# Will this change to a Trainium2 kernel pass its check?

The kernel runs 3 model parts in a row (mamba780, stable3, mt5d) on the 8 cores of one Trainium2 chip. It is written with Tile and Bass and kept as a source tree under src/, which a build step joins into one file. The check builds it, runs it in the instruction-level simulator with the race detector on, and compares the outputs with a reference. The source before the change passes.

## The change

~~~diff
--- a/src/common/exchange.py
+++ b/src/common/exchange.py
@@ -4,20 +4,24 @@
     def __init__(self, k, stack, shapes):
         inbox, outbox = k.arena.frame("inbox"), k.fixed
         self.k = k
-        self.got = {n: inbox.tile("in_" + n, [s[0], CORES, *s[1:]], d) for n, (s, d) in shapes.items()}
-        self.mine = {n: outbox.tile("out_" + n, list(s), d) for n, (s, d) in shapes.items()}
+        self.mine = {n: outbox.tile("out_" + n, list(s), d) for n, (s, d, _) in shapes.items()}
+        self.got = {n: inbox.tile("in_" + n, list(s) if trade else [s[0], CORES, *s[1:]], d) for n, (s, d, trade) in shapes.items()}
         self.cc = stack.enter_context(k.tc.collective(replica_groups=GROUP, shared_outs=[t[:] for t in self.got.values()], sems=len(shapes) + 1))
         *sems, self.local = self.cc.sems
         self.sem = dict(zip(shapes, sems))
         self.sent = 0
-    def gather(self, name):
+    def _send(self, name, **pattern):
         mine, got = self.mine[name], self.got[name]
-        free = " ".join("abcd"[: len(mine.shape) - 1])
-        n = self.cc.remote_dma_broadcast_einops(got[:], mine[:], remote_sem=self.sem[name], local_sem=self.local,
-                                                repeat=f"R p {free} -> S p R {free}")
+        n = self.cc.remote_dma_broadcast_einops(got[:], mine[:], remote_sem=self.sem[name], local_sem=self.local, **pattern)
         self.sent += self.k.nc.gpsimd.remote_dma_broadcast_local_sem_inc
         self.cc.wait_inc(self.sem[name], n, acquire=[got[:]])
         return got
+    def gather(self, name):
+        free = " ".join("abcd"[: len(self.mine[name].shape) - 1])
+        return self._send(name, repeat=f"R p {free} -> S p R {free}")
+    def trade(self, name):
+        free = " ".join("abcd"[: len(self.mine[name].shape) - 2])
+        return self._send(name, rearrange=f"R p S {free} -> S p R {free}")
     def finish(self):
         self.cc.wait_inc(self.local, self.sent, acquire_for_writing=[t[:] for t in self.mine.values()], block_collective=True)
 
--- a/src/common/kern.py
+++ b/src/common/kern.py
@@ -1,9 +1,11 @@
 from src.common.arena import Arena
+from src.common.stream import Stream
 class Kern:
     def __init__(self, tc, ins, outs, stack):
         self.tc, self.nc, self.ins, self.outs = tc, tc.nc, ins, outs
         self.arena = Arena(tc, stack)
         self.pid = tc.nc.partition_id()
+        self.stream = Stream(self)
         self.fixed = self.arena.frame("fixed")
     def bank(self, number, name, shape, dtype):
         return self.arena.bank(number, name, shape, dtype)
--- /dev/null
+++ b/src/common/stream.py
@@ -0,0 +1,14 @@
+from concourse import mybir
+WAIT = mybir.DependencyInfo(mybir.DependencyClass.Sync, mybir.DependencyReason.DATA)
+class Stream:
+    def __init__(self, k):
+        self.k, self.gate = k, None
+    def load(self, dst, src):
+        ins = self.k.nc.sync.dma_start(out=dst, in_=src)
+        if self.gate is not None:
+            self.k.tc.add_manual_dep(ins.ins, self.gate.ins.name, WAIT, reason="the stream pauses for an exchange")
+            self.gate = None
+        return ins
+    def hold(self, ins):
+        self.gate = ins
+
--- a/src/main.py
+++ b/src/main.py
@@ -2,12 +2,13 @@
 from src.common.kern import Kern
 from src.schedule import run
 ALL = ("core_a", "core_b", "hbm")
-BY_COLUMN = ("mamba780_w_z", "mamba780_w_dt", "mamba780_w_o", "stable3_w_q", "stable3_w_k", "stable3_w_v", "mt5d_w_gate", "mt5d_w_up")
+BY_COLUMN = ("mamba780_w_z", "mamba780_w_dt", "stable3_w_q", "stable3_w_k", "stable3_w_v", "mt5d_w_gate", "mt5d_w_up")
 BY_ENTRY = ("mamba780_dt_bias", "mamba780_a_log", "mamba780_skip", "mamba780_g_o")
 BY_HEAD = ("stable3_k_past", "stable3_v_past")
 def input_shard_spec():
     spec = {name: (None, ALL) for name in BY_COLUMN}
     spec |= {name: (ALL,) for name in BY_ENTRY}
+    spec["mamba780_w_o"] = (ALL, None)
     return spec | {name: (None, ALL, None, None) for name in BY_HEAD}
 def tile_stack_mamba780_stable3_mt5d_kernel(tc, ins, outs):
     with ExitStack() as stack:
--- a/src/mamba780/config.py
+++ b/src/mamba780/config.py
@@ -12,5 +12,6 @@
 EPS = 1e-5
 COLS = D // 8
 CUT = 64
+MIX = COLS // 2 + 1
 MSG = COLS // 2 + 4
 
--- a/src/mamba780/conv.py
+++ b/src/mamba780/conv.py
@@ -1,6 +1,6 @@
 from src.common.pe import chain
 from src.common.types import F4, FN, OP, P
-from src.mamba780.config import T, TAPS
+from src.mamba780.config import NCH, T, TAPS
 def silu2(k, out, x, th):
     k.nc.scalar.activation(th, x, FN.Tanh, scale=0.5)
     k.nc.vector.scalar_tensor_tensor(out, th, 1.0, x, OP.add, OP.mult)
@@ -12,4 +12,6 @@
     silu2(k, m.uS[:, part, :], ps[:], m.th[:, part, :])
 def gate(k, m):
     silu2(k, m.zS[:], m.z[:], m.zth[:])
+    for i in range(NCH):
+        k.nc.gpsimd.tensor_scalar(m.zG[:, i, :], m.zS[:, i, :], m.g_o_col[:, i : i + 1], None, OP.mult)
 
--- a/src/mamba780/load.py
+++ b/src/mamba780/load.py
@@ -3,15 +3,15 @@
 from src.common.types import BF, P
 from src.mamba780.config import KT, NCH, NU, OWN, TAPS, WIDE
 def load_x(k, m):
-    k.nc.sync.dma_start(out=m.x[:], in_=k.ins["mamba780_x"][:, :])
+    k.stream.load(m.x[:], k.ins["mamba780_x"][:, :])
 def load_weights(k, m):
-    nc, ins = k.nc, k.ins
-    nc.sync.dma_start(out=m.w_dt[:], in_=ins["mamba780_w_dt"].rearrange("(p j) n -> p j n", j=KT))
+    load, ins = k.stream.load, k.ins
+    load(m.w_dt[:], ins["mamba780_w_dt"].rearrange("(p j) n -> p j n", j=KT))
     wu = ins["mamba780_w_u"].rearrange("(p j) n -> p j n", j=KT)
-    nc.sync.dma_start(out=m.w_u[:, :, OWN:], in_=wu[:, :, WIDE:])
-    nc.sync.dma_start(out=m.w_u[:, :, 0:OWN], in_=wu[:, :, bass.ds(k.pid * OWN, OWN)])
-    nc.sync.dma_start(out=m.w_z[:], in_=ins["mamba780_w_z"].rearrange("(p j) n -> p j n", j=KT))
-    nc.sync.dma_start(out=m.w_o[:], in_=ins["mamba780_w_o"].rearrange("(c p) n -> p c n", p=P))
+    load(m.w_u[:, :, OWN:], wu[:, :, WIDE:])
+    load(m.w_u[:, :, 0:OWN], wu[:, :, bass.ds(k.pid * OWN, OWN)])
+    load(m.w_z[:], ins["mamba780_w_z"].rearrange("(p j) n -> p j n", j=KT))
+    load(m.w_o[:], ins["mamba780_w_o"].rearrange("(c p) n -> p c n", p=P))
 def load_small(k, m):
     act, ins, w = k.nc.scalar, k.ins, m.work
     m.g_a = w.tile("g_a", [P, KT], BF)
@@ -21,7 +21,7 @@
     m.taps = w.tile("taps", [TAPS, NU * P], BF)
     act.dma_start(out=m.taps[:, OWN:], in_=ins["mamba780_taps"][:, WIDE:])
     act.dma_start(out=m.taps[:, 0:OWN], in_=ins["mamba780_taps"][:, bass.ds(k.pid * OWN, OWN)])
-    m.skip = row_to_all(k, w, "skip", ins["mamba780_skip"], BF, queue=act)
+    m.skip = row_to_all(k, w, "skip", ins["mamba780_skip"], BF)
     m.g_o = w.tile("g_o", [NCH, P], BF)
-    act.dma_start(out=m.g_o[:], in_=ins["mamba780_g_o"].rearrange("(c p) -> c p", p=P))
+    k.nc.gpsimd.dma_start(out=m.g_o[:], in_=ins["mamba780_g_o"].rearrange("(c p) -> c p", p=P))
 
--- a/src/mamba780/mix.py
+++ b/src/mamba780/mix.py
@@ -1,6 +1,6 @@
 from src.common.pe import chain, flip
-from src.common.types import BF, F4, FN, OP, P
-from src.mamba780.config import HE, NCH, OWN, OWN_HEADS, T
+from src.common.types import BF, CORES, F4, FN, OP, P
+from src.mamba780.config import COLS, HE, NCH, OWN_HEADS, T
 def link(k, m):
     ps = k.bank(1, "link_ps", [P, T], F4)
     k.nc.tensor.matmul(ps[:], lhsT=m.uS[:, NCH, :], rhs=m.uS[:, NCH + 1, :], start=True, stop=True)
@@ -13,21 +13,24 @@
     m.val = m.work.tile("val", [T, OWN_HEADS, HE], BF)
     k.nc.vector.tensor_tensor(m.val[:], vt[:].rearrange("t c (b e) -> t (c b) e", e=HE), m.dt_half[:].unsqueeze(2).to_broadcast([T, OWN_HEADS, HE]), OP.mult)
 def mix(k, m, msg):
-    nc, w = k.nc, m.work
+    nc = k.nc
     pm = k.bank(2, "mix_ps", [P, NCH, T], F4)
     for i in range(NCH):
         for b in range(2):
             h = 2 * i + b
             nc.tensor.matmul(pm[b * HE : (b + 1) * HE, i, :], lhsT=m.val[:, h, :], rhs=m.faded[:, h, :], start=True, stop=False)
         nc.tensor.matmul(pm[:, i, :], lhsT=m.diag_skip[:, i, :], rhs=m.uS[:, i, :], start=False, stop=True)
-    mix_bf = w.tile("mix_bf", [P, NCH, T], BF)
-    nc.vector.scalar_tensor_tensor(mix_bf[:], pm[:], 0.5, m.zS[:], OP.mult, OP.mult)
-    sq = w.tile("mix_sq", [P, NCH, T], BF)
-    nc.scalar.activation(sq[:], mix_bf[:], FN.Square)
+    nc.vector.scalar_tensor_tensor(m.mixG[:], pm[:], 0.5, m.zG[:], OP.mult, OP.mult)
+    nc.vector.scalar_tensor_tensor(m.mix[:], pm[:], 0.5, m.zS[:], OP.mult, OP.mult)
+    sq = m.work.tile("mix_sq", [P, NCH, T], BF)
+    nc.scalar.activation(sq[:], m.mix[:], FN.Square)
+    for g in range(4):
+        ps = k.bank((0, 1, 5, 7)[g], f"part_ps{g}", [T, 2, COLS], F4)
+        cols = slice(2 * g * COLS, (2 * g + 2) * COLS)
+        chain(nc, ps[:].rearrange("t a n -> t (a n)"), ((m.mixG[:, i, :], m.w_o[:, i, cols]) for i in range(NCH)))
+        out = msg[:, 2 * g : 2 * g + 2, 0 : COLS // 2].bitcast(BF)
+        (nc.scalar.copy if g % 2 else nc.vector.tensor_copy)(out, ps[:])
     ss = k.bank(3, "mix_ss", [T, 1], F4)
     chain(nc, ss[:], ((sq[:, i, :], k.consts.ones[:, 0:1]) for i in range(NCH)))
-    out = msg[:, 0 : OWN // 2].bitcast(BF).rearrange("p (c t) -> p c t", t=T)
-    for i in range(NCH):
-        nc.vector.tensor_scalar(out[:, i, :], mix_bf[:, i, :], m.g_o_col[:, i : i + 1], None, OP.mult)
-    nc.vector.tensor_copy(msg[:, OWN // 2 :], ss[:])
+    nc.vector.tensor_copy(msg[:, :, COLS // 2], ss[:].to_broadcast([T, CORES]))
 
--- a/src/mamba780/out.py
+++ b/src/mamba780/out.py
@@ -2,15 +2,14 @@
 from src.common.norms import rsqrt_mean
 from src.common.pe import chain
 from src.common.types import AX, BF, CORES, F4, FN, OP
-from src.mamba780.config import COLS, CUT, EPS, NCH, OWN, T, WIDE
-def out(k, m, every, msg):
+from src.mamba780.config import COLS, CUT, EPS, T, WIDE
+def out(k, m, got, msg):
     nc, w = k.nc, m.work
     ss = w.tile("mix_total", [T, 1], F4)
-    nc.vector.tensor_reduce(ss[:], every[:, :, OWN // 2 :].rearrange("p r one -> p (r one)"), AX.X, OP.add)
+    first = nc.vector.tensor_reduce(ss[:], got[:, :, COLS // 2], AX.X, OP.add)
     rstd = rsqrt_mean(k, w, "mix", ss[:], WIDE, EPS)
     py = k.bank(2, "y0_ps", [T, COLS], F4)
-    blocks = [(r, i) for r in range(CORES) for i in range(NCH)]
-    chain(nc, py[:], ((every[:, r, i * T // 2 : (i + 1) * T // 2].bitcast(BF), m.w_o[:, b, :]) for b, (r, i) in enumerate(blocks)))
+    chain(nc, py[:], ((k.consts.ident[:], got[:, r, 0 : COLS // 2].bitcast(BF)) for r in range(CORES)))
     y = msg[:, 0 : COLS // 2].bitcast(BF)
     junk = w.tile("y0_junk", [T, COLS], BF)
     for i, (at, n) in enumerate(((0, CUT), (CUT, COLS - CUT))):
@@ -18,4 +17,5 @@
         nc.vector.scalar_tensor_tensor(y[:, part], py[:, part], rstd[:], m.x[:, bass.ds(k.pid * COLS + at, n)], OP.mult, OP.add,
                                        accum_out=msg[:, COLS // 2 + i : COLS // 2 + i + 1])
         nc.scalar.activation(junk[:, part], y[:, part], FN.Square, accum_out=msg[:, COLS // 2 + 2 + i : COLS // 2 + 3 + i])
+    return first
 
--- a/src/mamba780/plan.py
+++ b/src/mamba780/plan.py
@@ -1,5 +1,5 @@
 from src.common.types import BF, F4, P
-from src.mamba780.config import COLS, D, KT, NCH, NU, OWN, OWN_HEADS, T, TAPS, WIDE
+from src.mamba780.config import D, KT, NCH, NU, OWN, OWN_HEADS, T, TAPS
 class Mamba:
     pass
 def plan(k):
@@ -16,10 +16,13 @@
     m.th = f.tile("conv_th", [P, NU, T], F4)
     m.zth = f.tile("gate_th", [P, NCH, T], F4)
     m.x = b.tile("x", [T, D], BF)
-    m.w_o = b.tile("w_o", [P, WIDE // P, COLS], BF)
+    m.w_o = b.tile("w_o", [P, NCH, D], BF)
     m.uS = b.tile("uS", [P, NU, T], BF)
     m.zS = b.tile("zS", [P, NCH, T], F4)
     m.fade = b.tile("fade", [P, OWN_HEADS, T], BF)
+    m.zG = b.tile("zG", [P, NCH, T], F4)
+    m.mix = b.tile("mix_bf", [P, NCH, T], BF)
+    m.mixG = b.tile("mix_g", [P, NCH, T], BF)
     m.faded = b.tile("faded", [P, OWN_HEADS, T], BF)
     m.diag_skip = b.tile("diag_skip", [P, NCH, P], BF)
     return m
--- a/src/mamba780/project.py
+++ b/src/mamba780/project.py
@@ -10,8 +10,9 @@
         chain(k.nc, ps[:, n, :], ((m.w_u[:, j, i * P : (i + 1) * P], m.hT[:, j, :]) for j in range(KT)))
     part = slice(blocks[0], blocks[-1] + 1)
     copy(m.uT[:, part, TAPS - 1 :], ps[:])
-def project_z(k, m):
-    m.z = k.bank(6, "z_ps", [P, NCH, T], F4)
-    for i in range(NCH):
+def project_z(k, m, blocks):
+    if 0 in blocks:
+        m.z = k.bank(6, "z_ps", [P, NCH, T], F4)
+    for i in blocks:
         chain(k.nc, m.z[:, i, :], ((m.w_z[:, j, i * P : (i + 1) * P], m.hT[:, j, :]) for j in range(KT)))
 
--- a/src/mt5d/load.py
+++ b/src/mt5d/load.py
@@ -7,10 +7,9 @@
     for i, name in enumerate(("g_a", "g_c", "g_m")):
         k.nc.gpsimd.dma_start(out=d.gains[i * NK : (i + 1) * NK, :], in_=k.ins["mt5d_" + name].rearrange("(j p) -> j p", p=P))
 def load_weights(k, d, parts):
-    nc, ins = k.nc, k.ins
     heads = bass.ds(d.mine * P, P)
     def rows(tile, name, cols=slice(None)):
-        nc.sync.dma_start(out=tile[:], in_=ins["mt5d_" + name].rearrange("(j p) n -> p j n", p=P)[:, :, cols])
+        k.stream.load(tile[:], k.ins["mt5d_" + name].rearrange("(j p) n -> p j n", p=P)[:, :, cols])
     for tile, name in parts:
         rows(tile, name, heads if tile.shape[2] == P else slice(None))
 def gain_columns(k, d):
--- a/src/schedule.py
+++ b/src/schedule.py
@@ -1,7 +1,7 @@
 from src.common.consts import Consts
 from src.common.exchange import Exchange
 from src.common.tables import LOGS, TANH, switch
-from src.common.types import BF, ENG, F4, P
+from src.common.types import BF, CORES, ENG, F4, P
 from src.mamba780 import config as mc
 from src.mamba780 import conv, decay, mix, norm, out, project, small
 from src.mamba780 import load as m_load
@@ -18,47 +18,47 @@
 from src.stable3 import plan as s_plan
 from src.stable3 import project as s_project
 MESSAGES = {
-    "mix": ((mc.T, mc.OWN // 2 + 1), F4),
-    "y0": ((mc.T, mc.MSG), F4),
-    "heads": ((sc.E, sc.OWN_HEADS, sc.B), BF),
-    "y1a": ((P, sc.B), BF),
-    "y1r": ((sc.B, sc.COLS_R), BF),
-    "self": ((P, dc.B), BF),
-    "cross": ((P, dc.B), BF),
-    "hidden": ((P, dc.NH * dc.B), BF),
-    "y2": ((dc.B, P), BF),
+    "mix": ((mc.T, CORES, mc.MIX), F4, True),
+    "y0": ((mc.T, mc.MSG), F4, False),
+    "heads": ((sc.E, sc.OWN_HEADS, sc.B), BF, False),
+    "y1a": ((P, sc.B), BF, False),
+    "y1r": ((sc.B, sc.COLS_R), BF, False),
+    "self": ((P, dc.B), BF, False),
+    "cross": ((P, dc.B), BF, False),
+    "hidden": ((P, dc.NH * dc.B), BF, False),
+    "y2": ((dc.B, P), BF, False),
 }
 def run(k, stack):
     k.x = x = Exchange(k, stack, MESSAGES)
     stack.enter_context(k.tc.manual_schedule(engines={ENG.PE, ENG.DVE, ENG.Activation, ENG.SP}))
     m, s = m_plan(k), s_plan.plan(k)
+    switch(k, LOGS)
     m_load.load_x(k, m)
     m_load.load_small(k, m)
-    switch(k, LOGS)
     m_load.load_weights(k, m)
-    s_load.load_weights(k, s)
+    s_load.load_weights(k, s, 0)
     k.consts = Consts(k)
     decay.triangles(k, m)
     s_load.load_small(k, s)
+    fold.gains(k, s)
     mamba(k, m, x)
-    s_plan.plan_cache(k, s)
-    s_load.load_keys(k, s)
     fold.bias(k, s, 0)
     fold.fold(k, s, 0)
-    out.out(k, m, x.got["mix"], x.mine["y0"])
+    k.stream.hold(out.out(k, m, x.got["mix"], x.mine["y0"]))
+    s_load.load_weights(k, s, 1)
     y0 = x.gather("y0")
+    s_plan.plan_cache(k, s)
     s_plan.plan_vals(k, s, 5)
-    s_load.load_vals(k, s, 0)
     fold.bias(k, s, 1)
     fold.fold(k, s, 1)
     stable(k, s, x, y0)
     decoder(k, s, x)
     x.finish()
 def mamba(k, m, x):
+    norm.norm(k, m)
+    project.project_dt(k, m)
     small.columns(k, m)
-    norm.norm(k, m)
     small.diagonals(k, m)
-    project.project_dt(k, m)
     decay.steps(k, m)
     k.nc.vector.memset(m.uT[:, :, 0 : mc.TAPS - 1], 0.0)
     project.project_u(k, m, (3, 4), 1, k.nc.scalar.copy)
@@ -66,32 +66,37 @@
     conv.conv(k, m, (3, 4), 3)
     mix.link(k, m)
     project.project_u(k, m, (0, 1, 2), 2, k.nc.vector.tensor_copy)
+    project.project_z(k, m, (0,))
     conv.conv(k, m, (0, 1, 2), 4)
-    project.project_z(k, m)
+    project.project_z(k, m, (1, 2))
+    conv.gate(k, m)
     mix.values(k, m)
-    conv.gate(k, m)
     switch(k, LOGS)
     mix.mix(k, m, x.mine["mix"])
-    x.gather("mix")
+    x.trade("mix")
 def stable(k, s, x, y0):
-    fold.bias(k, s, 2)
-    fold.fold(k, s, 2)
     s_norm.weights(k, s)
     soft.masks(k, s)
     scores.prepare(k, s)
-    keys.turn_keys(k, s, range(0, 12))
-    s_norm.norm(k, s, y0)
+    k.stream.hold(s_norm.norm(k, s, y0))
+    s_load.load_weights(k, s, 2)
+    s_load.load_keys(k, s)
+    s_load.load_vals(k, s, 0)
     s_norm.rows(k, s, y0)
     s_project.project(k, s, 0)
     s_project.rotate(k, s, 0)
     s_project.project(k, s, 1)
     scores.queries(k, s)
-    s_project.project(k, s, 2)
+    fold.bias(k, s, 2)
+    fold.fold(k, s, 2)
     s_project.rotate(k, s, 1)
     s_project.new_scores(k, s)
+    keys.turn_keys(k, s, range(0, scores.PER))
+    s_project.project(k, s, 2)
     s_plan.plan_late(k, s)
     for g in range(scores.BANKS):
-        keys.turn_keys(k, s, range(max(12, g * scores.PER), (g + 1) * scores.PER))
+        if g:
+            keys.turn_keys(k, s, range(g * scores.PER, (g + 1) * scores.PER), (6, 7, 3, 4))
         scores.scores(k, s, g)
     s_plan.plan_vals(k, s, 3)
     s_load.load_vals(k, s, 5)
--- a/src/stable3/fold.py
+++ b/src/stable3/fold.py
@@ -1,5 +1,5 @@
 from src.common.pe import chain
-from src.common.types import F4, OP, P
+from src.common.types import F4, FN, OP, P
 from src.stable3.config import B, NA, NB, OWN
 def blocks(s, i):
     return [s.wA[:, i, j, :] for j in range(NA)] + [s.wB[:, i, j, :] for j in range(NB)]
@@ -8,10 +8,14 @@
     every = blocks(s, i) + [s.wC[:, i, j, :] for j in range(NA)]
     chain(k.nc, ps[:], ((s.bias[:, c : c + 1].to_broadcast([P, B]), w) for c, w in enumerate(every)))
     k.nc.scalar.copy(s.bw[:, i, :], ps[:])
+def gains(k, s):
+    s.gain_f = k.fixed.tile("s_gain_f", [P, NA + NB + NA], F4)
+    k.nc.gpsimd.tensor_copy(s.gain_f[:], s.gain[:])
 def fold(k, s, i):
+    nc, gain = k.nc, s.gain_f
     for c, w in enumerate(blocks(s, i)):
-        k.nc.vector.tensor_scalar(w, w, s.gain[:, c : c + 1], None, OP.mult)
+        nc.scalar.activation(w, w, FN.Copy, scale=gain[:, c : c + 1])
         if c < NA:
             at = NA + NB + c
-            k.nc.vector.scalar_tensor_tensor(w, s.wC[:, i, c, :], s.gain[:, at : at + 1], w, OP.mult, OP.add)
+            nc.vector.scalar_tensor_tensor(w, s.wC[:, i, c, :], gain[:, at : at + 1], w, OP.mult, OP.add)
 
--- a/src/stable3/keys.py
+++ b/src/stable3/keys.py
@@ -4,9 +4,9 @@
 PER = KEY_CHUNK // 2
 def turned(s, i):
     return s.keys[i // PER][:].rearrange("p (a c n) -> p a c n", a=PER, c=BLOCKS)[:, i % PER, :, :]
-def turn_keys(k, s, pairs):
+def turn_keys(k, s, pairs, banks=(6, 7)):
     for i in pairs:
-        ps = k.bank(6 + i % 2, f"kT_ps{i}", [P, BLOCKS, P], BF)
+        ps = k.bank(banks[i % len(banks)], f"kT_ps{i}", [P, BLOCKS, P], BF)
         pair = turned(s, i)
         for c in range(BLOCKS):
             flip(k, ps[:, c, :], pair[:, c, :])
--- a/src/stable3/load.py
+++ b/src/stable3/load.py
@@ -15,25 +15,23 @@
     s.bias, s.gain = cols
     s.cos = row_to_all(k, f, "cos", ins["stable3_cos"][0, :], BF, rows=B)
     s.sin = row_to_all(k, f, "sin", ins["stable3_sin"][0, :], BF, rows=B)
-def load_weights(k, s):
-    nc, ins = k.nc, k.ins
-    for i, name in enumerate("qkv"):
-        w = ins["stable3_w_" + name]
-        nc.sync.dma_start(out=s.wA[:, i, :, :], in_=w[0:START_B, :].rearrange("(p s) n -> p s n", s=NA))
-        nc.sync.dma_start(out=s.wB[:, i, :, :], in_=w[START_B:START_C, :].rearrange("(p s) n -> p s n", s=NB))
-        nc.sync.dma_start(out=s.wC[:, i, :, :], in_=w[START_C:D, :].rearrange("(p s) n -> p s n", s=NA))
+def load_weights(k, s, i):
+    w = k.ins["stable3_w_" + "qkv"[i]]
+    k.stream.load(s.wA[:, i, :, :], w[0:START_B, :].rearrange("(p s) n -> p s n", s=NA))
+    k.stream.load(s.wB[:, i, :, :], w[START_B:START_C, :].rearrange("(p s) n -> p s n", s=NB))
+    k.stream.load(s.wC[:, i, :, :], w[START_C:D, :].rearrange("(p s) n -> p s n", s=NA))
 def load_keys(k, s):
     src = k.ins["stable3_k_past"].rearrange("b h (sh sl) e -> (h sh) b (sl e)", sl=SLO)
     for i, t in enumerate(s.keys):
         b = i * KEY_CHUNK
-        k.nc.sync.dma_start(out=t[:].rearrange("p (b n) -> p b n", b=KEY_CHUNK), in_=src[:, b : b + KEY_CHUNK, :])
+        k.stream.load(t[:].rearrange("p (b n) -> p b n", b=KEY_CHUNK), src[:, b : b + KEY_CHUNK, :])
 def load_vals(k, s, first):
     src = k.ins["stable3_v_past"].rearrange("(g a) h (sh sl) e -> (a h sh) g (sl e)", a=TWO, sl=VLO)
     for i in range(first, len(s.vals)):
         t, g = s.vals[i], i * VAL_CHUNK
-        k.nc.sync.dma_start(out=t[:, 0 : VAL_CHUNK * VLO * E].rearrange("p (g n) -> p g n", g=VAL_CHUNK), in_=src[:, g : g + VAL_CHUNK, :])
+        k.stream.load(t[:, 0 : VAL_CHUNK * VLO * E].rearrange("p (g n) -> p g n", g=VAL_CHUNK), src[:, g : g + VAL_CHUNK, :])
 def load_out(k, s, which):
     w = k.ins["stable3_w_o"].rearrange("(h e) n -> e h n", e=E)
     first, n, at = {"a": (k.pid * COLS_A, COLS_A, 0), "r": (k.pid * COLS_R + START_R, COLS_R, COLS_A)}[which]
-    k.nc.sync.dma_start(out=s.w_o[:, :, at : at + n], in_=w[:, :, bass.ds(first, n)])
+    k.stream.load(s.w_o[:, :, at : at + n], w[:, :, bass.ds(first, n)])
 
--- a/src/stable3/norm.py
+++ b/src/stable3/norm.py
@@ -12,7 +12,7 @@
     nc, w = k.nc, s.work
     sums = y0[:, :, COLS // 2 :].rearrange("t r (c a) -> t r c a", a=2)
     part = w.tile("s_parts", [T, CORES, 2, 2], F4)
-    nc.vector.tensor_tensor(part[:], sums, s.counts[:], OP.mult)
+    first = nc.vector.tensor_tensor(part[:], sums, s.counts[:], OP.mult)
     mean = w.tile("s_mean", [T, 2], F4)
     nc.vector.tensor_reduce(mean[:], part[:].rearrange("t r c a -> t c r a"), AX.XY, OP.add)
     sq = w.tile("s_sq", [T, 1], F4)
@@ -29,6 +29,7 @@
         for i in range(4):
             flip(k, ps[:, i, :], split[4 * g + i])
         (nc.scalar.copy if g == 1 else nc.vector.tensor_copy)(s.xT[:, 4 * g : 4 * g + 4, :], ps[:, :, FIRST:])
+    return first
 def rows(k, s, y0):
     nc = k.nc
     rows = y0[:, :, 0 : COLS // 2].bitcast(BF)
--- a/src/stable3/scores.py
+++ b/src/stable3/scores.py
@@ -32,13 +32,13 @@
             u0, n = todo[mine[0]][1], len(mine)
             nc.tensor.matmul(ps[:, j, u0 * OWN_HEADS : (u0 + n) * OWN_HEADS], lhsT=kT[:, c, :],
                              rhs=s.q[:, mine[0] : mine[0] + n, :, i], start=False, stop=j == PER - 1 and c == BLOCKS - 1)
-    half = PER // 2
-    nc.vector.tensor_copy(s.s_sb[:, g * PER : g * PER + half, :], ps[:, 0:half, :])
-    nc.scalar.copy(s.s_sb[:, g * PER + half : (g + 1) * PER, :], ps[:, half:, :])
+    (nc.scalar.copy if g == 1 else nc.vector.tensor_copy)(s.s_sb[:, g * PER : (g + 1) * PER, :], ps[:])
 def by_sequence(k, s):
-    s.t = k.bank(2, "t_ps", [B, OWN_HEADS, SLO, SHI], F4)
+    s.t = []
     cols = s.s_sb[:].rearrange("p a (x l h) -> p (a x) l h", l=SLO, h=OWN_HEADS)
     for h in range(OWN_HEADS):
+        ps = k.bank((2, 3, 4, 6)[h], f"t_ps{h}", [B, SLO, P], F4)
         for sl in range(SLO):
-            k.nc.tensor.matmul(s.t[:, h, sl, :], lhsT=cols[:, :, sl, h], rhs=k.consts.ident_f[:, h * SHI : (h + 1) * SHI], start=True, stop=True)
+            k.nc.tensor.transpose(ps[:, sl, :], cols[:, :, sl, h], k.consts.ident_f[:])
+        s.t.append(ps[:, :, h * SHI : (h + 1) * SHI])
 
--- a/src/stable3/soft.py
+++ b/src/stable3/soft.py
@@ -5,27 +5,21 @@
 def soft(k, s):
     nc, w = k.nc, s.late
     col = [B, OWN_HEADS]
-    top = w.tile("s_top", col, F4)
-    nc.vector.tensor_reduce(top[:], s.t[:].rearrange("b h l x -> b h (l x)"), AX.X, OP.max)
-    nc.vector.tensor_tensor(top[:], top[:], s.s_new[:], OP.max)
-    low = w.tile("s_low", col, F4)
-    nc.vector.tensor_scalar(low[:], top[:], -SCALE, None, OP.mult)
-    gap = w.tile("s_gap", col, F4)
+    top, low, gap, total, fresh, inv = (w.tile("s_" + n, col, F4) for n in ("top", "low", "gap", "sum", "fresh", "inv"))
+    prob = w.tile("s_prob", [B, OWN_HEADS, SLO, SHI], F4)
+    for h in range(OWN_HEADS):
+        one = slice(h, h + 1)
+        nc.vector.tensor_reduce(top[:, one], s.t[h], AX.XY, OP.max)
+        nc.vector.tensor_tensor(top[:, one], top[:, one], s.s_new[:, one], OP.max)
+        nc.vector.tensor_scalar(low[:, one], top[:, one], -SCALE, None, OP.mult)
+        nc.scalar.activation(prob[:, h, :, :], s.t[h], FN.Exp, bias=low[:, one], scale=SCALE, accum_out=total[:, one])
     nc.vector.tensor_tensor(gap[:], s.s_new[:], top[:], OP.subtract)
-    prob = w.tile("s_prob", [B, OWN_HEADS, SLO * SHI], F4)
-    total = w.tile("s_sum", col, F4)
-    for h in range(OWN_HEADS):
-        nc.scalar.activation(prob[:, h, :], s.t[:, h, :, :].rearrange("b l x -> b (l x)"), FN.Exp, bias=low[:, h : h + 1], scale=SCALE, accum_out=total[:, h : h + 1])
-    fresh = w.tile("s_fresh", col, F4)
     nc.scalar.activation(fresh[:], gap[:], FN.Exp, scale=SCALE)
     nc.vector.tensor_tensor(total[:], total[:], fresh[:], OP.add)
-    inv = w.tile("s_inv", col, F4)
     nc.vector.reciprocal(inv[:], total[:])
-    s.fresh = w.tile("s_fresh_normed", col, F4)
-    nc.vector.tensor_tensor(s.fresh[:], fresh[:], inv[:], OP.mult)
     normed = w.tile("s_normed", [B, VLO, OWN_HEADS, VHI], BF)
     for h in range(OWN_HEADS):
-        src = prob[:, h, :].rearrange("b (l v two) -> b two l v", l=SLO, two=2)
+        src = prob[:, h, :, :].rearrange("b l (v two) -> b two l v", two=2)
         dst = normed[:, :, h, :].rearrange("b (two l) v -> b two l v", two=2)
         if h % 2:
             nc.scalar.activation(dst, src, FN.Copy, scale=inv[:, h : h + 1])
@@ -35,13 +29,12 @@
     for a in range(TWO):
         for sl in range(VLO):
             flip(k, ps[a * 64 : a * 64 + 64, sl, :, :].rearrange("p g a -> p (g a)"), normed[:, sl, :, :].rearrange("b h x -> b (h x)"))
+    s.fresh = w.tile("s_fresh_normed", col, F4)
+    nc.vector.tensor_tensor(s.fresh[:], fresh[:], inv[:], OP.mult)
+    pT = w.tile("pT", [P, TWO, VLO, G], BF)
+    nc.vector.tensor_copy(pT[:].rearrange("p a l g -> p l g a"), ps[:])
     for n in range(TWO * OWN_HEADS):
-        a = n // OWN_HEADS
-        mask = s.p_mask[:, n : n + 1]
-        if n % 2:
-            nc.scalar.activation(s.p[:, n, :, :], ps[:, :, :, a], FN.Copy, scale=mask)
-        else:
-            nc.vector.tensor_scalar(s.p[:, n, :, :], ps[:, :, :, a], mask, None, OP.mult)
+        nc.vector.tensor_scalar(s.p[:, n, :, :], pT[:, n // OWN_HEADS, :, :], s.p_mask[:, n : n + 1], None, OP.mult)
 def masks(k, s):
     s.p_mask = k.fixed.tile("p_mask", [P, TWO * OWN_HEADS], F4)
     t = s.p_mask[:]
~~~

## Review

The diff moves memory, the order of loads and the PSUM banks in src/schedule.py. This look reads lines 30 to 109 of the schedule before the change: which calls of plan and load stand around the changed lines, and what comes after the scores?

~~~text
$ cat -n src/schedule.py | sed -n '30,109p'
30	}
31	def run(k, stack):
32	    k.x = x = Exchange(k, stack, MESSAGES)
33	    stack.enter_context(k.tc.manual_schedule(engines={ENG.PE, ENG.DVE, ENG.Activation, ENG.SP}))
34	    m, s = m_plan(k), s_plan.plan(k)
35	    m_load.load_x(k, m)
36	    m_load.load_small(k, m)
37	    switch(k, LOGS)
38	    m_load.load_weights(k, m)
39	    s_load.load_weights(k, s)
40	    k.consts = Consts(k)
41	    decay.triangles(k, m)
42	    s_load.load_small(k, s)
43	    mamba(k, m, x)
44	    s_plan.plan_cache(k, s)
45	    s_load.load_keys(k, s)
46	    fold.bias(k, s, 0)
47	    fold.fold(k, s, 0)
48	    out.out(k, m, x.got["mix"], x.mine["y0"])
49	    y0 = x.gather("y0")
50	    s_plan.plan_vals(k, s, 5)
51	    s_load.load_vals(k, s, 0)
52	    fold.bias(k, s, 1)
53	    fold.fold(k, s, 1)
54	    stable(k, s, x, y0)
55	    decoder(k, s, x)
56	    x.finish()
57	def mamba(k, m, x):
58	    small.columns(k, m)
59	    norm.norm(k, m)
60	    small.diagonals(k, m)
61	    project.project_dt(k, m)
62	    decay.steps(k, m)
63	    k.nc.vector.memset(m.uT[:, :, 0 : mc.TAPS - 1], 0.0)
64	    project.project_u(k, m, (3, 4), 1, k.nc.scalar.copy)
65	    decay.fade(k, m)
66	    conv.conv(k, m, (3, 4), 3)
67	    mix.link(k, m)
68	    project.project_u(k, m, (0, 1, 2), 2, k.nc.vector.tensor_copy)
69	    conv.conv(k, m, (0, 1, 2), 4)
70	    project.project_z(k, m)
71	    mix.values(k, m)
72	    conv.gate(k, m)
73	    switch(k, LOGS)
74	    mix.mix(k, m, x.mine["mix"])
75	    x.gather("mix")
76	def stable(k, s, x, y0):
77	    fold.bias(k, s, 2)
78	    fold.fold(k, s, 2)
79	    s_norm.weights(k, s)
80	    soft.masks(k, s)
81	    scores.prepare(k, s)
82	    keys.turn_keys(k, s, range(0, 12))
83	    s_norm.norm(k, s, y0)
84	    s_norm.rows(k, s, y0)
85	    s_project.project(k, s, 0)
86	    s_project.rotate(k, s, 0)
87	    s_project.project(k, s, 1)
88	    scores.queries(k, s)
89	    s_project.project(k, s, 2)
90	    s_project.rotate(k, s, 1)
91	    s_project.new_scores(k, s)
92	    s_plan.plan_late(k, s)
93	    for g in range(scores.BANKS):
94	        keys.turn_keys(k, s, range(max(12, g * scores.PER), (g + 1) * scores.PER))
95	        scores.scores(k, s, g)
96	    s_plan.plan_vals(k, s, 3)
97	    s_load.load_vals(k, s, 5)
98	    s_load.load_out(k, s, "a")
99	    scores.by_sequence(k, s)
100	    soft.soft(k, s)
101	    values.new_values(k, s)
102	    values.pads(k, s)
103	    values.values(k, s, x.mine["heads"][:])
104	def decoder(k, s, x):
105	    d = d_plan.plan(k)
106	    d_load.load_small(k, d)
107	    d_load.load_weights(k, d, ((d.w_q, "w_q"), (d.w_k, "w_k"), (d.w_v, "w_v"), (d.mem, "mem"), (d.w_ck, "w_ck"), (d.w_cv, "w_cv")))
108	    d_load.load_weights(k, d, ((d.w_o, "w_o"), (d.w_cq, "w_cq"), (d.w_co, "w_co")))
109	    s_load.load_out(k, s, "r")
~~~

The schedule shows plan_cache, plan_vals and plan_late placed between engine work, and the diff moves plan_cache past the y0 gather. This look opens the plan of stable3, named by the s_plan calls in src/schedule.py: where do the keys, vals and late tiles lie?

~~~text
$ cat -n src/stable3/plan.py | sed -n '1,70p'
1	from src.common.types import BF, F4, P
2	from src.mamba780.config import T
3	from src.stable3.config import B, COLS_A, COLS_R, D, E, G, HEADS, KEY_CHUNK, NA, NB, OWN, OWN_HEADS, PAD, PAIRS, SLO, TWO, UNITS, VAL_CHUNK, VLO
4	EARLY = 44_416
5	class Stable:
6	    pass
7	def plan(k):
8	    s = Stable()
9	    proj, early = k.arena.frame("proj"), k.arena.frame("vals", skip=EARLY)
10	    s.work = early
11	    s.wA = proj.tile("wA", [P, 3, NA, OWN], BF)
12	    s.wB = proj.tile("wB", [P, 3, NB, OWN], BF)
13	    s.wC = proj.tile("wC", [P, 3, NA, OWN], BF)
14	    s.bw = k.fixed.tile("s_bw", [B, 3, OWN], F4)
15	    s.x = k.fixed.tile("s_x", [T, D], BF)
16	    s.xn = early.tile("s_xn", [T, D - 1024], BF)
17	    s.xT = early.tile("s_xT", [P, NA + NB, B], BF)
18	    s.qkv = k.fixed.tile("s_qkv", [B, 3, OWN_HEADS, E], F4)
19	    s.q_pad = early.tile("q_pad", [B, OWN_HEADS, PAD + E + PAD], BF)
20	    s.zero = early.tile("zero_q", [P, 512], BF)
21	    return s
22	def plan_cache(k, s):
23	    keys, s.val_frame = k.arena.frame("keys"), k.arena.frame("vals")
24	    s.keys = [keys.tile(f"keys{i}", [P, KEY_CHUNK * SLO * E], BF) for i in range(B // KEY_CHUNK)]
25	    s.vals = []
26	def plan_vals(k, s, n):
27	    for i in range(len(s.vals), len(s.vals) + n):
28	        pad = 64 if i == G // VAL_CHUNK - 1 else 0
29	        s.vals.append(s.val_frame.tile(f"vals{i}", [P, VAL_CHUNK * VLO * E + pad], BF))
30	def plan_late(k, s):
31	    late = k.arena.frame("proj")
32	    s.late = late
33	    s.s_sb = late.tile("s_sb", [P, PAIRS, UNITS * OWN_HEADS], F4)
34	    s.p = late.tile("p_diag", [P, TWO * OWN_HEADS, VLO, G], BF)
35	    s.w_o = k.arena.frame("proj", skip=17920).tile("s_w_o", [E, HEADS, COLS_A + COLS_R], BF)
~~~

The kernel holds tiles in k.arena frames and PSUM in k.arena.bank, both reached through src/common/kern.py. This look lists lines on frames, regions and banks in src/common: where does each tile get its offset and size?

~~~text
$ grep -rnE 'frame\(|region|\.bank\(|def |close\(|base|offset|addr|release' src/common
src/common/kern.py:3:    def __init__(self, tc, ins, outs, stack):
src/common/kern.py:7:        self.fixed = self.arena.frame("fixed")
src/common/kern.py:8:    def bank(self, number, name, shape, dtype):
src/common/kern.py:9:        return self.arena.bank(number, name, shape, dtype)
src/common/arena.py:10:    def __init__(self, arena, region, skip=0):
src/common/arena.py:11:        self.arena, self.region = arena, region
src/common/arena.py:12:        self.base, self.size = REGIONS[region], SIZES[region]
src/common/arena.py:14:    def tile(self, name, shape, dtype):
src/common/arena.py:17:        assert self.top <= self.size, f"region {self.region}: {name} ends at {self.top} of {self.size}"
src/common/arena.py:18:        return self.arena.sbuf.tile(shape, dtype, name=name, offset=self.base + at)
src/common/arena.py:20:    def __init__(self, tc, stack):
src/common/arena.py:23:    def frame(self, region, skip=0):
src/common/arena.py:24:        return Frame(self, region, skip)
src/common/arena.py:25:    def bank(self, number, name, shape, dtype):
src/common/arena.py:26:        return self.psum.tile(shape, dtype, name=name, offset=number * BANK)
src/common/tables.py:3:def switch(k, table):
src/common/consts.py:4:    def __init__(self, k):
src/common/consts.py:15:def select(nc, tile, keep, fill, per_row, per_col, base=0):
src/common/consts.py:16:    nc.gpsimd.affine_select(out=tile, in_=tile, compare_op=keep, fill=fill, base=base,
src/common/bcast.py:1:def row_to_all(k, frame, name, dram, dtype, rows=128, queue=None):
src/common/exchange.py:4:    def __init__(self, k, stack, shapes):
src/common/exchange.py:5:        inbox, outbox = k.arena.frame("inbox"), k.fixed
src/common/exchange.py:13:    def gather(self, name):
src/common/exchange.py:21:    def finish(self):
src/common/pe.py:1:def chain(nc, out, pairs, first=True, last=True):
src/common/pe.py:6:def flip(k, out, in_):
src/common/softmax.py:2:def softmax(k, frame, name, score, scale):
src/common/norms.py:2:def rsqrt_mean(k, frame, name, total, count, eps):
~~~

src/stable3/plan.py lines 31-35 show that late tiles and s_w_o share the region proj, with s_w_o at skip 17920, and src/common/arena.py holds the offsets. This look asks for region bases, sizes and rounding.

~~~text
$ cat -n src/common/arena.py | sed -n '1,30p'
1	from math import prod
2	from src.common.types import SIZE
3	KB = 1024
4	BANK = 2 * KB
5	SIZES = {"keys": 60 * KB, "vals": 60 * KB + 128, "proj": 37 * KB + 512, "inbox": 28 * KB, "fixed": 22 * KB}
6	LIMIT = 212_800
7	REGIONS = {name: sum(list(SIZES.values())[:i]) for i, name in enumerate(SIZES)}
8	assert sum(SIZES.values()) <= LIMIT
9	class Frame:
10	    def __init__(self, arena, region, skip=0):
11	        self.arena, self.region = arena, region
12	        self.base, self.size = REGIONS[region], SIZES[region]
13	        self.top = skip
14	    def tile(self, name, shape, dtype):
15	        at = self.top
16	        self.top += -(-prod(shape[1:]) * SIZE[dtype] // 32) * 32
17	        assert self.top <= self.size, f"region {self.region}: {name} ends at {self.top} of {self.size}"
18	        return self.arena.sbuf.tile(shape, dtype, name=name, offset=self.base + at)
19	class Arena:
20	    def __init__(self, tc, stack):
21	        self.sbuf = stack.enter_context(tc.sbuf_pool(name="arena", bufs=1))
22	        self.psum = stack.enter_context(tc.psum_pool(name="banks", bufs=1))
23	    def frame(self, region, skip=0):
24	        return Frame(self, region, skip)
25	    def bank(self, number, name, shape, dtype):
26	        return self.psum.tile(shape, dtype, name=name, offset=number * BANK)
~~~

The byte totals of the late frame and of the tiles of frames b and f in mamba780 need constants of src/stable3/config.py and src/mamba780/config.py. This look asks which numbers stand behind SLO, VLO, SHI, G, PAIRS, UNITS, KEY_CHUNK, NCH, KT, NU and D.

~~~text
$ grep -rnE '^[A-Z][A-Z0-9_, ]* = ' src
src/main.py:4:ALL = ("core_a", "core_b", "hbm")
src/main.py:5:BY_COLUMN = ("mamba780_w_z", "mamba780_w_dt", "mamba780_w_o", "stable3_w_q", "stable3_w_k", "stable3_w_v", "mt5d_w_gate", "mt5d_w_up")
src/main.py:6:BY_ENTRY = ("mamba780_dt_bias", "mamba780_a_log", "mamba780_skip", "mamba780_g_o")
src/main.py:7:BY_HEAD = ("stable3_k_past", "stable3_v_past")
src/stable3/config.py:1:B = 96
src/stable3/config.py:2:FIRST = 32
src/stable3/config.py:3:D = 2560
src/stable3/config.py:4:HEADS, OWN_HEADS, E = 32, 4, 80
src/stable3/config.py:5:OWN = OWN_HEADS * E
src/stable3/config.py:6:PAST = 128
src/stable3/config.py:7:SCALE = 0.111803399
src/stable3/config.py:8:EPS = 1e-6
src/stable3/config.py:9:TURN = 10
src/stable3/config.py:10:NA, NB = 8, 4
src/stable3/config.py:11:START_B, START_C = 1024, 1536
src/stable3/config.py:12:SHI, SLO = 32, 4
src/stable3/config.py:13:PAIRS = B // 2
src/stable3/config.py:14:BLOCKS = 5
src/stable3/config.py:15:UNITS = 2 * SLO
src/stable3/config.py:16:PAD = 128
src/stable3/config.py:17:VHI, VLO, TWO = 16, 8, 2
src/stable3/config.py:18:G = B // TWO
src/stable3/config.py:19:COLS_A, COLS_R, START_R = 128, 192, 1024
src/stable3/config.py:20:KEY_CHUNK, VAL_CHUNK = 12, 6
src/stable3/plan.py:4:EARLY = 44_416
src/stable3/scores.py:5:BANKS = 3
src/stable3/scores.py:6:PER = PAIRS // BANKS
src/stable3/keys.py:4:PER = KEY_CHUNK // 2
src/mamba780/config.py:1:T = 128
src/mamba780/config.py:2:D = 1536
src/mamba780/config.py:3:KT = D // 128
src/mamba780/config.py:4:HEADS, HE = 48, 64
src/mamba780/config.py:5:OWN_HEADS = HEADS // 8
src/mamba780/config.py:6:OWN = OWN_HEADS * HE
src/mamba780/config.py:7:NCH = OWN // 128
src/mamba780/config.py:8:WIDE = 3072
src/mamba780/config.py:9:STATE = 128
src/mamba780/config.py:10:NU = NCH + 2
src/mamba780/config.py:11:TAPS = 4
src/mamba780/config.py:12:EPS = 1e-5
(80 lines in all)
~~~

The diff's pT comes from w = s.late, and plan_late puts s_w_o in the same region. This look asks for late frames, arena frames and .tile( calls in src/stable3, with name and shape: which other tiles are placed, and in what order?

~~~text
$ grep -rnE '\.tile\(|late|arena\.frame' src/stable3
src/stable3/soft.py:6:    nc, w = k.nc, s.late
src/stable3/soft.py:8:    top = w.tile("s_top", col, F4)
src/stable3/soft.py:11:    low = w.tile("s_low", col, F4)
src/stable3/soft.py:13:    gap = w.tile("s_gap", col, F4)
src/stable3/soft.py:15:    prob = w.tile("s_prob", [B, OWN_HEADS, SLO * SHI], F4)
src/stable3/soft.py:16:    total = w.tile("s_sum", col, F4)
src/stable3/soft.py:19:    fresh = w.tile("s_fresh", col, F4)
src/stable3/soft.py:22:    inv = w.tile("s_inv", col, F4)
src/stable3/soft.py:24:    s.fresh = w.tile("s_fresh_normed", col, F4)
src/stable3/soft.py:26:    normed = w.tile("s_normed", [B, VLO, OWN_HEADS, VHI], BF)
src/stable3/soft.py:46:    s.p_mask = k.fixed.tile("p_mask", [P, TWO * OWN_HEADS], F4)
src/stable3/norm.py:7:    s.counts = k.fixed.tile("counts", [T, CORES, 2, 2], F4)
src/stable3/norm.py:14:    part = w.tile("s_parts", [T, CORES, 2, 2], F4)
src/stable3/norm.py:16:    mean = w.tile("s_mean", [T, 2], F4)
src/stable3/norm.py:18:    sq = w.tile("s_sq", [T, 1], F4)
src/stable3/norm.py:20:    var = w.tile("s_var", [T, 1], F4)
src/stable3/values.py:4:    s.v_new = s.late.tile("v_new", [B, OWN_HEADS, P], BF)
src/stable3/project.py:15:    part = [w.tile(f"turn{i}{j}", n, F4) for j in range(4)]
src/stable3/project.py:22:    prod = w.tile("s_prod", [B, OWN_HEADS, E], F4)
src/stable3/project.py:24:    s.s_new = w.tile("s_new", [B, OWN_HEADS], F4)
src/stable3/plan.py:9:    proj, early = k.arena.frame("proj"), k.arena.frame("vals", skip=EARLY)
src/stable3/plan.py:11:    s.wA = proj.tile("wA", [P, 3, NA, OWN], BF)
src/stable3/plan.py:12:    s.wB = proj.tile("wB", [P, 3, NB, OWN], BF)
src/stable3/plan.py:13:    s.wC = proj.tile("wC", [P, 3, NA, OWN], BF)
src/stable3/plan.py:14:    s.bw = k.fixed.tile("s_bw", [B, 3, OWN], F4)
src/stable3/plan.py:15:    s.x = k.fixed.tile("s_x", [T, D], BF)
src/stable3/plan.py:16:    s.xn = early.tile("s_xn", [T, D - 1024], BF)
src/stable3/plan.py:17:    s.xT = early.tile("s_xT", [P, NA + NB, B], BF)
src/stable3/plan.py:18:    s.qkv = k.fixed.tile("s_qkv", [B, 3, OWN_HEADS, E], F4)
src/stable3/plan.py:19:    s.q_pad = early.tile("q_pad", [B, OWN_HEADS, PAD + E + PAD], BF)
src/stable3/plan.py:20:    s.zero = early.tile("zero_q", [P, 512], BF)
src/stable3/plan.py:23:    keys, s.val_frame = k.arena.frame("keys"), k.arena.frame("vals")
src/stable3/plan.py:24:    s.keys = [keys.tile(f"keys{i}", [P, KEY_CHUNK * SLO * E], BF) for i in range(B // KEY_CHUNK)]
src/stable3/plan.py:29:        s.vals.append(s.val_frame.tile(f"vals{i}", [P, VAL_CHUNK * VLO * E + pad], BF))
src/stable3/plan.py:30:def plan_late(k, s):
src/stable3/plan.py:31:    late = k.arena.frame("proj")
src/stable3/plan.py:32:    s.late = late
src/stable3/plan.py:33:    s.s_sb = late.tile("s_sb", [P, PAIRS, UNITS * OWN_HEADS], F4)
src/stable3/plan.py:34:    s.p = late.tile("p_diag", [P, TWO * OWN_HEADS, VLO, G], BF)
src/stable3/plan.py:35:    s.w_o = k.arena.frame("proj", skip=17920).tile("s_w_o", [E, HEADS, COLS_A + COLS_R], BF)
(43 lines in all)
~~~

With the rounding to 32 in src/common/arena.py line 16 the sizes are s_sb 6144, p_diag 6144, six small tiles 192, prob 2048, normed 1024, s_fresh_normed 32 and pT 1536, so 17120. v_new (src/stable3/values.py line 4) would add 1024 and end at 18144, beyond s_w_o at 17920. This look asks what v_new holds.

~~~text
$ cat -n src/stable3/values.py | sed -n '1,60p'
1	from src.common.types import BF, F4, OP, P
2	from src.stable3.config import B, E, G, OWN_HEADS, TWO, VAL_CHUNK, VLO
3	def new_values(k, s):
4	    s.v_new = s.late.tile("v_new", [B, OWN_HEADS, P], BF)
5	    k.nc.gpsimd.memset(s.v_new[:], 0.0)
6	    k.nc.vector.tensor_tensor(s.v_new[:, :, 0:E], s.qkv[:, 2, :, :], s.fresh[:].unsqueeze(2).to_broadcast([B, OWN_HEADS, E]), OP.mult)
7	def pads(k, s):
8	    k.nc.gpsimd.memset(s.vals[-1][:, VAL_CHUNK * VLO * E :], 0.0)
9	def window(s, g, sl):
10	    at = ((g % VAL_CHUNK) * VLO + sl) * E
11	    t = s.vals[g // VAL_CHUNK]
12	    return t[:, at : at + P] if at + P <= t.shape[1] else t[:, at : at + E]
13	def values(k, s, mixT):
14	    nc = k.nc
15	    ps = k.bank(4, "mix_ps_s", [P, G, TWO, OWN_HEADS], F4)
16	    even_odd = k.consts.ident[0:B, 0:B].rearrange("b (g a) -> b g a", a=TWO)
17	    for h in range(OWN_HEADS):
18	        for a in range(TWO):
19	            nc.tensor.matmul(ps[:, :, a, h], lhsT=s.v_new[:, h, :], rhs=even_odd[:, :, a], start=h == 0 and a == 0, stop=False)
20	    for g in range(G):
21	        for sl in range(VLO):
22	            w = window(s, g, sl)
23	            nc.tensor.matmul(ps[0 : w.shape[1], g, :, :], lhsT=w, rhs=s.p[:, :, sl, g], start=False, stop=g == G - 1 and sl == VLO - 1)
24	    nc.vector.tensor_copy(mixT.rearrange("e h (g a) -> e h g a", a=TWO), ps[0:E, :, :, :].rearrange("e g a h -> e h g a"))
~~~

The late frame would run into s_w_o by 18144 - 17920 = 224 bytes in this sum. This look asks where s.w_o and v_new are read or written.

~~~text
$ grep -rnE 'w_o\[|w_o\b.*lhsT|rhs=s\.w_o|v_new|load_out' src
src/stable3/values.py:4:    s.v_new = s.late.tile("v_new", [B, OWN_HEADS, P], BF)
src/stable3/values.py:5:    k.nc.gpsimd.memset(s.v_new[:], 0.0)
src/stable3/values.py:6:    k.nc.vector.tensor_tensor(s.v_new[:, :, 0:E], s.qkv[:, 2, :, :], s.fresh[:].unsqueeze(2).to_broadcast([B, OWN_HEADS, E]), OP.mult)
src/stable3/values.py:19:            nc.tensor.matmul(ps[:, :, a, h], lhsT=s.v_new[:, h, :], rhs=even_odd[:, :, a], start=h == 0 and a == 0, stop=False)
src/stable3/load.py:35:def load_out(k, s, which):
src/stable3/load.py:38:    k.nc.sync.dma_start(out=s.w_o[:, :, at : at + n], in_=w[:, :, bass.ds(first, n)])
src/stable3/out.py:11:    chain(nc, ps[:], ((s.w_o[:, i, 0:COLS_A], x) for i, x in enumerate(heads(every))), first=False)
src/stable3/out.py:17:    chain(nc, ps[:], ((x, s.w_o[:, i, COLS_A:]) for i, x in enumerate(heads(every))), first=False)
src/mamba780/load.py:14:    nc.sync.dma_start(out=m.w_o[:], in_=ins["mamba780_w_o"].rearrange("(c p) n -> p c n", p=P))
src/mamba780/out.py:13:    chain(nc, py[:], ((every[:, r, i * T // 2 : (i + 1) * T // 2].bitcast(BF), m.w_o[:, b, :]) for b, (r, i) in enumerate(blocks)))
src/schedule.py:98:    s_load.load_out(k, s, "a")
src/schedule.py:109:    s_load.load_out(k, s, "r")
src/mt5d/attend.py:21:            chain(nc, ps[:, i, :], ((w_o[:, r, c * P : (c + 1) * P], every[:, r, :]) for r in range(NK)))
~~~

In the library, when a pool tile is asked for at an offset that overlaps an older tile, is the older one released, refused, or made to wait? This look asks where lib/concourse/tile.py speaks of overlap and release.

~~~text
$ grep -rnE 'overlap|released|use.after|uninit' lib/concourse/tile.py
(library or docs, not printed)
~~~

Line 2724 of lib/concourse/tile.py names a pool's released flag, but the list did not show what an explicit offset does. v_new is placed after load_out a (src/schedule.py line 98) and before load_out r (line 109). This look asks where offset tiles are checked, released or read after release.

~~~text
$ grep -rnE 'offset: |evict|after release|stale|no longer|overlapp|reused|\boverlap\b|was released|has been released' lib/concourse
(library or docs, not printed)
~~~

The Rust parts are stubs, so the pages on Tile remain. This look asks which pages in docs describe a tile at an explicit offset that overlaps a live one, and an access after the release.

~~~text
$ grep -rnE 'overlap|offset=|after (its|the|a) release|released tile|stale' docs
(library or docs, not printed)
~~~

The lib list shows an offset argument in the tile_rust.pyi stub; the docs list points to docs/trainium-docs/programming-models/02-tile.md lines 48-56, Tile offsets. This look asks whether an older tile may still be written and read after an overlapping one is written, and whether that is a refusal, a cycle or stale bytes.

~~~text
$ cat -n docs/trainium-docs/programming-models/02-tile.md | sed -n '44,90p'
(library or docs, not printed)
~~~

The page answers the question of the wait: where tiles placed with offset= overlap, Tile holds the first write to a tile until every tile that was written before it on those bytes has been used for the last time. v_new ends at 18144, s_w_o starts at 17920. The last matmuls on s_w_o likely need the gathered heads, which need v_new. The order of the stream holds, the inbox, the banks and frame b were not worked out and stay open. Does the build find this cycle?

## Verdict

1. The diff adds pT to the late frame of stable3. src/stable3/plan.py lines 31-35 put that frame at the start of region proj and s_w_o in the same region at 17920.
2. With the rounding of src/common/arena.py line 16 and the constants of src/stable3/config.py: s_sb 6144, p_diag 6144, six small tiles 192, s_prob 2048, s_normed 1024, s_fresh_normed 32, pT 1536. The sum is 17120. v_new (src/stable3/values.py line 4) adds 1024 and ends at 18144, 224 bytes into s_w_o. Without pT it ends at 16608, clear of it. The assert in arena.py line 17 compares only with the region size 38400.
3. src/schedule.py line 98 loads part a of s_w_o before new_values at line 101. By the Tile page, the first write of v_new, the memset of values.py line 5, waits for the last use of s_w_o.
4. Those uses are src/stable3/out.py lines 11 and 17, over heads(every), likely the gathered heads. The heads are written at values.py line 24 from the matmuls of line 19, which read v_new. The memset waits for its own successors: a cycle.
5. Open, as they were not worked out: the gate of the stream against the sync queue, the trade pattern and its count, the size of frame b with zG and mix_g added (w_o keeps its 9216 bytes), and PSUM banks 5 and 7 in mix. The cycle of step 4 weighs most, and it decides at the build.

Forecast: deadlock.

## The check

~~~text
tile_stack_mamba780_stable3_mt5d.py: 41 modules, 1140 lines
E   concourse.bass_interp.DeadlockException: Deadlock detected!
E   Tile a_mask_1981 (needed by I-1982, InstMemset from src/mt5d/attend.py:27) is waiting for a slot of tag 'offset=61440 bytes=384 bufs=1 align_bytes=32' of pool 'arena' (bufs=1); live tiles on the bytes of that tag's free slots: vals0_583.
E   Tile v_new_1549 (needed by I-1550, InstMemset from src/stable3/values.py:5) is waiting for a slot of tag 'offset=140128 bytes=1024 bufs=1 align_bytes=32' of pool 'arena' (bufs=1); live tiles on the bytes of that tag's free slots: s_w_o_987.
E   If tiles on the same bytes must be live at the same time, give one of them other bytes, for example with offset= or a larger ring window.
Core 0 deadlocked waiting for tile slot a_mask_1981 (space=SB, bytes=49152, tag=Some("offset=61440 bytes=384 bufs=1 align_bytes=32_arena_95")) in I-1982
Core 0 deadlocked waiting for tile slot v_new_1549 (space=SB, bytes=131072, tag=Some("offset=140128 bytes=1024 bufs=1 align_bytes=32_arena_95")) in I-1550
(cores stuck: [0]; every core's waits and its program are in check.log)
1 failed
~~~

## Finding the cause

The output confirms the cycle: v_new at 140128, that is proj base 123008 plus 17120, waits for s_w_o. s_w_o takes 20480 bytes from 17920 and ends at the region size 38400, so it cannot move up. This look asks who reads or writes s_sb, s.vals and s.t: is s_sb, at offset 0 of proj, dead when pT is written?

~~~text
$ grep -rnE 's_sb|pT|s\.vals|s\.t\b|frame\("proj"' src
src/stable3/soft.py:12:        nc.vector.tensor_reduce(top[:, one], s.t[h], AX.XY, OP.max)
src/stable3/soft.py:15:        nc.scalar.activation(prob[:, h, :, :], s.t[h], FN.Exp, bias=low[:, one], scale=SCALE, accum_out=total[:, one])
src/stable3/soft.py:34:    pT = w.tile("pT", [P, TWO, VLO, G], BF)
src/stable3/soft.py:35:    nc.vector.tensor_copy(pT[:].rearrange("p a l g -> p l g a"), ps[:])
src/stable3/soft.py:37:        nc.vector.tensor_scalar(s.p[:, n, :, :], pT[:, n // OWN_HEADS, :, :], s.p_mask[:, n : n + 1], None, OP.mult)
src/stable3/values.py:8:    k.nc.gpsimd.memset(s.vals[-1][:, VAL_CHUNK * VLO * E :], 0.0)
src/stable3/values.py:11:    t = s.vals[g // VAL_CHUNK]
src/stable3/plan.py:9:    proj, early = k.arena.frame("proj"), k.arena.frame("vals", skip=EARLY)
src/stable3/plan.py:25:    s.vals = []
src/stable3/plan.py:27:    for i in range(len(s.vals), len(s.vals) + n):
src/stable3/plan.py:29:        s.vals.append(s.val_frame.tile(f"vals{i}", [P, VAL_CHUNK * VLO * E + pad], BF))
src/stable3/plan.py:31:    late = k.arena.frame("proj")
src/stable3/plan.py:33:    s.s_sb = late.tile("s_sb", [P, PAIRS, UNITS * OWN_HEADS], F4)
src/stable3/plan.py:35:    s.w_o = k.arena.frame("proj", skip=17920).tile("s_w_o", [E, HEADS, COLS_A + COLS_R], BF)
src/stable3/scores.py:35:    (nc.scalar.copy if g == 1 else nc.vector.tensor_copy)(s.s_sb[:, g * PER : (g + 1) * PER, :], ps[:])
src/stable3/scores.py:37:    s.t = []
src/stable3/scores.py:38:    cols = s.s_sb[:].rearrange("p a (x l h) -> p (a x) l h", l=SLO, h=OWN_HEADS)
src/stable3/scores.py:43:        s.t.append(ps[:, :, h * SHI : (h + 1) * SHI])
src/stable3/load.py:30:    for i in range(first, len(s.vals)):
src/stable3/load.py:31:        t, g = s.vals[i], i * VAL_CHUNK
src/common/types.py:5:OP = mybir.AluOpType
src/mt5d/plan.py:19:    d.memT = k.arena.frame("proj").tile("d_memT", [P, NK, MEM], BF)
src/mt5d/attend.py:51:    pT = w.tile("a_pT", [B, OWN_HEADS, B], BF)
src/mt5d/attend.py:52:    nc.vector.tensor_copy(pT[:], pps[:])
src/mt5d/attend.py:56:        nc.tensor.matmul(mps[part, :], lhsT=v[:, part], rhs=pT[:, h, :], start=True, stop=True)
src/mt5d/attend.py:76:        pT = w.tile(f"c_pT{h}", [P, NM, B], BF)
src/mt5d/attend.py:79:        nc.vector.tensor_copy(pT[:], pps[:])
src/mt5d/attend.py:81:        chain(nc, mps[part, :], ((d.v[:, c, part], pT[:, c, :]) for c in range(NM)))
~~~

The message also names a_mask at offset 61440, waiting for vals0. This look asks which tiles of mt5d lie in which region.

~~~text
$ grep -rnE 'frame\(|a_mask|\.tile\(' src/mt5d
src/mt5d/norm.py:7:    sq = w.tile(name + "_sq", [P, NK, B], BF)
src/mt5d/plan.py:8:    f = k.arena.frame("keys")
src/mt5d/plan.py:9:    d.mem = f.tile("d_mem", [P, NM, D], BF)
src/mt5d/plan.py:10:    d.w_ck, d.w_cv, d.w_q, d.w_k, d.w_v, d.w_cq = (f.tile("d_w_" + n, [P, NK, P], BF) for n in ("ck", "cv", "q", "k", "v", "cq"))
src/mt5d/plan.py:11:    d.w_o, d.w_co = (f.tile("d_w_" + n, [P, NK, D], BF) for n in ("o", "co"))
src/mt5d/plan.py:12:    d.w_gate, d.w_up = (f.tile("d_w_" + n, [P, NK, OWN_HID], BF) for n in ("gate", "up"))
src/mt5d/plan.py:13:    d.w_down = f.tile("d_w_down", [P, HID // P, P], BF)
src/mt5d/plan.py:14:    d.kT = f.tile("d_kT", [P, MEM], BF)
src/mt5d/plan.py:15:    d.v = f.tile("d_v", [P, NM, P], BF)
src/mt5d/plan.py:18:    d.work = k.arena.frame("vals")
src/mt5d/plan.py:19:    d.memT = k.arena.frame("proj").tile("d_memT", [P, NK, MEM], BF)
src/mt5d/plan.py:20:    d.mask = d.work.tile("a_mask", [B, B], F4)
src/mt5d/ffn.py:8:    a = w.tile("gelu_a", shape, F4)
src/mt5d/ffn.py:9:    b = w.tile("gelu_b", shape, F4)
src/mt5d/ffn.py:24:    gu = w.tile("f_gu", [P, 2, NH, B], F4)
src/mt5d/ffn.py:28:    d.own = w.tile("f_own", [P, B], F4)
src/mt5d/attend.py:10:    out = d.work.tile(name, [P, B], BF)
src/mt5d/attend.py:15:    out = w.tile(name + "_x", [P, NK, B], F4)
src/mt5d/attend.py:16:    low = w.tile(name + "_xb", [P, NK, B], BF)
src/mt5d/attend.py:37:    qT, kT, v = w.tile("a_q", [P, B], BF), w.tile("a_k", [P, B], BF), w.tile("a_v", [B, P], BF)
src/mt5d/attend.py:41:    score = w.tile("a_score", [B, OWN_HEADS, B], F4)
src/mt5d/attend.py:51:    pT = w.tile("a_pT", [B, OWN_HEADS, B], BF)
src/mt5d/attend.py:63:    qT = w.tile("c_q", [P, B], BF)
src/mt5d/attend.py:76:        pT = w.tile(f"c_pT{h}", [P, NM, B], BF)
src/mt5d/load.py:6:    d.gains = k.fixed.tile("d_gains", [3 * NK, P], BF)
src/mt5d/load.py:18:    d.gain = k.fixed.tile("d_gain", [P, 3 * NK], F4)
~~~

The cycle step over src/stable3/out.py lines 11 and 17 was only called likely. This look asks what heads(every) holds and so whether the last uses of s_w_o depend on v_new through the gather of heads.

~~~text
$ cat -n src/stable3/out.py | sed -n '1,30p'
1	from concourse import bass
2	from src.common.pe import chain, flip
3	from src.common.types import BF, CORES, F4, P
4	from src.stable3.config import B, COLS_A, COLS_R, FIRST, OWN_HEADS, START_R
5	def heads(every):
6	    return [every[:, r, h, :] for r in range(CORES) for h in range(OWN_HEADS)]
7	def out_a(k, s, every, msg):
8	    nc = k.nc
9	    ps = k.bank(1, "y1_a_ps", [COLS_A, B], F4)
10	    nc.tensor.matmul(ps[:], lhsT=s.x[:, bass.ds(k.pid * COLS_A, COLS_A)], rhs=k.consts.ident[:, FIRST:], start=True, stop=False)
11	    chain(nc, ps[:], ((s.w_o[:, i, 0:COLS_A], x) for i, x in enumerate(heads(every))), first=False)
12	    nc.vector.tensor_copy(msg[:], ps[:])
13	def out_r(k, s, every, msg):
14	    nc = k.nc
15	    ps = k.bank(2, "y1_r_ps", [B, COLS_R], F4)
16	    nc.tensor.matmul(ps[:], lhsT=k.consts.ident[:, FIRST:], rhs=s.x[:, bass.ds(k.pid * COLS_R + START_R, COLS_R)], start=True, stop=False)
17	    chain(nc, ps[:], ((x, s.w_o[:, i, COLS_A:]) for i, x in enumerate(heads(every))), first=False)
18	    nc.scalar.copy(msg[:], ps[:])
19	def rows_r(k, got):
20	    k.nc.gpsimd.dma_start(out=k.outs[1][:, START_R:].rearrange("b (r n) -> b r n", n=COLS_R), in_=got[:])
21	def rows_a(k, frame, got):
22	    y = frame.tile("y1_rows", [B, START_R], BF)
23	    for g in range(0, CORES, 4):
24	        ps = k.bank(7, f"y1_rows_ps{g}", [B, 4, P], BF)
25	        for i in range(4):
26	            flip(k, ps[:, i, :], got[:, g + i, :])
27	        k.nc.scalar.copy(y[:, g * P : (g + 4) * P].rearrange("t (a b) -> t a b", b=P), ps[:])
28	    k.nc.gpsimd.dma_start(out=k.outs[1][:, 0:START_R], in_=y[:])
~~~

The schedule after load_out r decides where the gather of heads stands. This look asks in what order decoder calls gather, y1a and y1r.

~~~text
$ cat -n src/schedule.py | sed -n '80,150p'
80	    scores.prepare(k, s)
81	    k.stream.hold(s_norm.norm(k, s, y0))
82	    s_load.load_weights(k, s, 2)
83	    s_load.load_keys(k, s)
84	    s_load.load_vals(k, s, 0)
85	    s_norm.rows(k, s, y0)
86	    s_project.project(k, s, 0)
87	    s_project.rotate(k, s, 0)
88	    s_project.project(k, s, 1)
89	    scores.queries(k, s)
90	    fold.bias(k, s, 2)
91	    fold.fold(k, s, 2)
92	    s_project.rotate(k, s, 1)
93	    s_project.new_scores(k, s)
94	    keys.turn_keys(k, s, range(0, scores.PER))
95	    s_project.project(k, s, 2)
96	    s_plan.plan_late(k, s)
97	    for g in range(scores.BANKS):
98	        if g:
99	            keys.turn_keys(k, s, range(g * scores.PER, (g + 1) * scores.PER), (6, 7, 3, 4))
100	        scores.scores(k, s, g)
101	    s_plan.plan_vals(k, s, 3)
102	    s_load.load_vals(k, s, 5)
103	    s_load.load_out(k, s, "a")
104	    scores.by_sequence(k, s)
105	    soft.soft(k, s)
106	    values.new_values(k, s)
107	    values.pads(k, s)
108	    values.values(k, s, x.mine["heads"][:])
109	def decoder(k, s, x):
110	    d = d_plan.plan(k)
111	    d_load.load_small(k, d)
112	    d_load.load_weights(k, d, ((d.w_q, "w_q"), (d.w_k, "w_k"), (d.w_v, "w_v"), (d.mem, "mem"), (d.w_ck, "w_ck"), (d.w_cv, "w_cv")))
113	    d_load.load_weights(k, d, ((d.w_o, "w_o"), (d.w_cq, "w_cq"), (d.w_co, "w_co")))
114	    s_load.load_out(k, s, "r")
115	    d_load.load_weights(k, d, ((d.w_gate, "w_gate"), (d.w_up, "w_up"), (d.w_down, "w_down")))
116	    heads = x.gather("heads")
117	    d_plan.plan_work(k, d)
118	    attend.mask(k, d)
119	    d_load.gain_columns(k, d)
120	    s_out.out_a(k, s, heads, x.mine["y1a"])
121	    y1 = x.gather("y1a")
122	    d_load.fold(k, d, 0, (d.w_q, d.w_k, d.w_v))
123	    x0 = y1[:, 0 : dc.NK, :]
124	    attend.self_attend(k, d, x0, x.mine["self"])
125	    mixed = x.gather("self")
126	    memory.turn(k, d)
127	    memory.keys(k, d)
128	    d_load.fold(k, d, 1, (d.w_cq,))
129	    x1, x1b = attend.project_back(k, d, "a", mixed, d.w_o, x0)
130	    memory.values(k, d)
131	    attend.cross_attend(k, d, x1, x1b, x.mine["cross"])
132	    mixed = x.gather("cross")
133	    d_load.fold(k, d, 2, (d.w_gate, d.w_up))
134	    x2, x2b = attend.project_back(k, d, "c", mixed, d.w_co, x1)
135	    ffn.hidden(k, d, x2, x2b, x.mine["hidden"], lambda: switch(k, TANH))
136	    every = x.gather("hidden")
137	    s_out.out_r(k, s, heads, x.mine["y1r"])
138	    s_out.rows_a(k, d.work, y1)
139	    ffn.down(k, d, every, x.mine["y2"])
140	    y2 = x.gather("y2")
141	    s_out.rows_r(k, x.gather("y1r"))
142	    ffn.store(k, y2)
~~~

The patch would touch the line of pT in src/stable3/soft.py. This look asks for the order of the reads of s.t, ps and pT.

~~~text
$ cat -n src/stable3/soft.py | sed -n '1,45p'
1	from src.common.consts import select
2	from src.common.pe import flip
3	from src.common.types import AX, BF, F4, FN, OP, P
4	from src.stable3.config import B, G, TWO, OWN_HEADS, SCALE, SHI, SLO, VHI, VLO
5	def soft(k, s):
6	    nc, w = k.nc, s.late
7	    col = [B, OWN_HEADS]
8	    top, low, gap, total, fresh, inv = (w.tile("s_" + n, col, F4) for n in ("top", "low", "gap", "sum", "fresh", "inv"))
9	    prob = w.tile("s_prob", [B, OWN_HEADS, SLO, SHI], F4)
10	    for h in range(OWN_HEADS):
11	        one = slice(h, h + 1)
12	        nc.vector.tensor_reduce(top[:, one], s.t[h], AX.XY, OP.max)
13	        nc.vector.tensor_tensor(top[:, one], top[:, one], s.s_new[:, one], OP.max)
14	        nc.vector.tensor_scalar(low[:, one], top[:, one], -SCALE, None, OP.mult)
15	        nc.scalar.activation(prob[:, h, :, :], s.t[h], FN.Exp, bias=low[:, one], scale=SCALE, accum_out=total[:, one])
16	    nc.vector.tensor_tensor(gap[:], s.s_new[:], top[:], OP.subtract)
17	    nc.scalar.activation(fresh[:], gap[:], FN.Exp, scale=SCALE)
18	    nc.vector.tensor_tensor(total[:], total[:], fresh[:], OP.add)
19	    nc.vector.reciprocal(inv[:], total[:])
20	    normed = w.tile("s_normed", [B, VLO, OWN_HEADS, VHI], BF)
21	    for h in range(OWN_HEADS):
22	        src = prob[:, h, :, :].rearrange("b l (v two) -> b two l v", two=2)
23	        dst = normed[:, :, h, :].rearrange("b (two l) v -> b two l v", two=2)
24	        if h % 2:
25	            nc.scalar.activation(dst, src, FN.Copy, scale=inv[:, h : h + 1])
26	        else:
27	            nc.vector.tensor_scalar(dst, src, inv[:, h : h + 1], None, OP.mult)
28	    ps = k.bank(3, "p_ps", [P, VLO, G, TWO], BF)
29	    for a in range(TWO):
30	        for sl in range(VLO):
31	            flip(k, ps[a * 64 : a * 64 + 64, sl, :, :].rearrange("p g a -> p (g a)"), normed[:, sl, :, :].rearrange("b h x -> b (h x)"))
32	    s.fresh = w.tile("s_fresh_normed", col, F4)
33	    nc.vector.tensor_tensor(s.fresh[:], fresh[:], inv[:], OP.mult)
34	    pT = w.tile("pT", [P, TWO, VLO, G], BF)
35	    nc.vector.tensor_copy(pT[:].rearrange("p a l g -> p l g a"), ps[:])
36	    for n in range(TWO * OWN_HEADS):
37	        nc.vector.tensor_scalar(s.p[:, n, :, :], pT[:, n // OWN_HEADS, :, :], s.p_mask[:, n : n + 1], None, OP.mult)
38	def masks(k, s):
39	    s.p_mask = k.fixed.tile("p_mask", [P, TWO * OWN_HEADS], F4)
40	    t = s.p_mask[:]
41	    k.nc.gpsimd.memset(t, 1.0)
42	    select(k.nc, t, OP.is_ge, 0.0, 1, -VHI)
43	    select(k.nc, t, OP.is_ge, 0.0, -1, VHI, base=VHI - 1)
~~~

heads(every) in src/stable3/out.py line 5 is the gather of heads. The grep shows s_sb last read through cols in by_sequence, scores.py line 38, before soft. a_mask shares the vals region with vals0, which values.py line 23 reads after v_new. Does the kernel pass with pT on the bytes of s_sb?

v_new waits for the slot of s_w_o: its offset 140128 is the base 123008 of region proj plus 17120, and its 1024 bytes end at 18144, while s_w_o starts at 17920. The change set this off with the 1536 bytes of pT in the late frame (src/stable3/soft.py line 34). load_out a (src/schedule.py line 103) writes s_w_o first. The memset of src/stable3/values.py line 5 then needs the last use of s_w_o, the chain of src/stable3/out.py line 17, which reads the gathered heads, which come from the matmuls that read v_new. a_mask follows from this: it needs vals0 free, and vals0 is read at values.py line 23 behind those matmuls. s_w_o fills its region up to 38400, so the patch puts pT elsewhere: on s_sb, whose last reads are the transposes in by_sequence.

~~~diff
--- a/src/stable3/soft.py
+++ b/src/stable3/soft.py
@@ -31,7 +31,7 @@
             flip(k, ps[a * 64 : a * 64 + 64, sl, :, :].rearrange("p g a -> p (g a)"), normed[:, sl, :, :].rearrange("b h x -> b (h x)"))
     s.fresh = w.tile("s_fresh_normed", col, F4)
     nc.vector.tensor_tensor(s.fresh[:], fresh[:], inv[:], OP.mult)
-    pT = w.tile("pT", [P, TWO, VLO, G], BF)
+    pT = k.arena.frame("proj").tile("pT", [P, TWO, VLO, G], BF)
     nc.vector.tensor_copy(pT[:].rearrange("p a l g -> p l g a"), ps[:])
     for n in range(TWO * OWN_HEADS):
         nc.vector.tensor_scalar(s.p[:, n, :, :], pT[:, n // OWN_HEADS, :, :], s.p_mask[:, n : n + 1], None, OP.mult)
~~~

The cycle should go: pT takes bytes 0 to 1535 of proj, inside s_sb, and v_new ends at 16608, below 17920. The build likely completes and the outputs likely match; a fault in the trade or the stream gate would show only now.

~~~text
tile_stack_mamba780_stable3_mt5d.py: 41 modules, 1140 lines
Relative error of output 0 in the simulator: 4.136e-03
Relative error of output 1 in the simulator: 5.132e-03
Relative error of output 2 in the simulator: 7.882e-03
1 passed
~~~

## Why

The change placed pT, 1536 bytes, in the late frame of region proj (src/stable3/soft.py). That moved v_new to bytes 17120 through 18143 of proj, while s_w_o starts at 17920. load_out a writes s_w_o before the memset in src/stable3/values.py line 5 first writes v_new. The last matmuls on s_w_o, in src/stable3/out.py line 17, read the gathered heads, computed from v_new, so each waited on the other. The scheduler's message at the build names v_new waiting for s_w_o. With pT alone moved onto the bytes of s_sb, the check passed.

In the source before the change and in the version that passed, v_new ended at 16608, below s_w_o; where it reached into those bytes, the build deadlocked.

Read before the verdict: src/schedule.py:30-109, src/stable3/plan.py:1-70, src/common/arena.py:1-30, src/stable3/values.py:1-60, docs/trainium-docs/programming-models/02-tile.md:44-90.
